# Will this change to a Trainium2 kernel pass its check?

The kernel runs 4 model parts in a row (deberta, fastc, griffin, zamba) on the 8 cores of one Trainium2 chip. It is written with Tile and Bass and kept as a source tree under src/, which a build step joins into one file. The check builds it, runs it in the instruction-level simulator with the race detector on, and compares the outputs with a reference. The source before the change passes.

## The change

~~~diff
--- a/src/deberta/qkv.py
+++ b/src/deberta/qkv.py
@@ -48,21 +48,22 @@
         nc.vector.tensor_tensor(out=k[f"keys_own{half}"][:], in0=ps, in1=bias, op=ALU.add).then_inc(k.dve, 1)
         done[(k.dve, v + 2 + half)] = [k[f"keys_own{half}"][:]]
     return p + 3, a, v + 3, g
-def queries(k, n, ws):
+def queries(k, n, half, ws):
     p, a, v, g = n
     nc, b8 = k.nc, k["stat"][:, 56:62]
-    nc.vector.tensor_scalar(out=b8, in0=k["cols0"][:, 6:12], scalar1=0.125, scalar2=None, op0=ALU.mult).then_inc(k.dve, 1)
-    nc.vector.wait_ge(k.dve, v + 1)
-    for half in range(2):
-        half_ready(k, WQ, half)
-        ps = by_feature(k, ws.view(FIRST + WQ, C, D), half, 0, T, 4 + half)
-        bias = b8[:, 3 * half : 3 * half + 3].unsqueeze(2).to_broadcast([128, 3, T])
-        nc.vector.wait_ge(k.pe, p + 1 + half)
-        for odd in range(2):
-            rows, first = slice(64 * odd, 64 * odd + 64), 6 * half + odd
-            out = k["qz"][rows, first : first + 5 : 2, :]
-            nc.vector.scalar_tensor_tensor(out=out, in0=ps[rows, :, ::-1], scalar=0.125, in1=bias[rows], op0=ALU.mult, op1=ALU.add).then_inc(k.dve, 1)
-    return p + 2, a, v + 5, g
+    if half == 0:
+        nc.vector.tensor_scalar(out=b8, in0=k["cols0"][:, 6:12], scalar1=0.125, scalar2=None, op0=ALU.mult).then_inc(k.dve, 1)
+        v += 1
+        nc.vector.wait_ge(k.dve, v)
+    half_ready(k, WQ, half)
+    ps = by_feature(k, ws.view(FIRST + WQ, C, D), half, 0, T, 4 + half)
+    bias = b8[:, 3 * half : 3 * half + 3].unsqueeze(2).to_broadcast([128, 3, T])
+    nc.vector.wait_ge(k.pe, p + 1)
+    for odd in range(2):
+        rows, first = slice(64 * odd, 64 * odd + 64), 6 * half + odd
+        out = k["qz"][rows, first : first + 5 : 2, :]
+        nc.vector.scalar_tensor_tensor(out=out, in0=ps[rows, :, ::-1], scalar=0.125, in1=bias[rows], op0=ALU.mult, op1=ALU.add).then_inc(k.dve, 1)
+    return p + 1, a, v + 2, g
 def values(k, n, ws, done):
     p, a, v, g = n
     nc, w = k.nc, ws.view(FIRST + WV, C, D)
--- a/src/deberta/sections.py
+++ b/src/deberta/sections.py
@@ -15,7 +15,7 @@
         k.pid_act, k.pid_sp = nc.scalar.partition_id(), nc.sync.partition_id()
         load.load_rows(k, done)
         nc.sync.wait_ge(k.got[0], 48)
-        for i, half in ((0, 1), (1, 0), (1, 1), (2, 0), (2, 1)):
+        for i, half in ((0, 1), (1, 0), (2, 0), (2, 1), (1, 1)):
             qkv.load(k, ws, i, half, w[i])
         load.load_bias(k, 0)
         done[(k.got[4], 48)] = [k["pos0"][:]]
@@ -23,8 +23,9 @@
         n = build_consts(k)
         n = qkv.turn_x(k, n)
         n = qkv.keys(k, n, ws, done)
-        n = qkv.queries(k, n, ws)
+        n = qkv.queries(k, n, 0, ws)
         n = qkv.values(k, n, ws, done)
+        n = qkv.queries(k, n, 1, ws)
         close(k, done, n, "ident twice rev ones ones32 half cols0 stat x16 xT qz vrows vrows2 w0 w1 w2 banks0 banks1 banks2 banks3")
     for half in range(2):
         gather(k, k[f"keys{half}"][:], k[f"keys_own{half}"][:], "R p m t -> S p R m t")
~~~

## Review

The diff splits queries in qkv.py into two halves, moves the second half behind values, and moves the load of (1, 1) to the end of its loop. This look reads qkv.py from the top: what do load, half_ready, by_feature and keys wait on, and which PSUM banks do they use?

~~~text
$ cat -n src/deberta/qkv.py | sed -n '1,80p'
1	from concourse import mybir
2	from src.deberta.config import C, D, EDGE, FIRST, OWN, T, WK, WQ, WV
3	ALU = mybir.AluOpType
4	VECTORS = 54
5	def turn_x(k, n):
6	    p, a, v, g = n
7	    nc, ps = k.nc, k.bank16(7)[:, 0 : C * T]
8	    nc.tensor.wait_ge(k.pool, g)
9	    nc.tensor.wait_ge(k.got[0], 48)
10	    for c in range(C):
11	        mm = nc.tensor.transpose(ps[:, c * T : c * T + T], k["x16"][0:T, c * 128 : c * 128 + 128], k["ident"][0:T, 0:T])
12	    mm.then_inc(k.pe, 1)
13	    nc.vector.wait_ge(k.pe, p + 1)
14	    nc.vector.tensor_copy(out=k["xT"][:], in_=ps.rearrange("p (c t) -> p c t", t=T)).then_inc(k.dve, 1)
15	    return p + 1, a, v + 1, g
16	def turn_vectors(k, p):
17	    nc, cols = k.nc, k.bank16(6)[:, 0:VECTORS]
18	    nc.tensor.wait_ge(k.got[1], 96)
19	    nc.tensor.transpose(cols, k["vrows"][0:VECTORS, :], k["ident"][0:VECTORS, 0:VECTORS]).then_inc(k.pe, 1)
20	    nc.vector.wait_ge(k.pe, p + 1)
21	    nc.vector.tensor_copy(out=k["cols0"][:, 0:VECTORS], in_=cols).then_inc(k.dve, 1)
22	def by_feature(k, w, half, lo, n, bank):
23	    ps = k.bank(bank)[:, 0 : 3 * n].rearrange("p (m t) -> p m t", t=n)
24	    for m in range(3):
25	        for c in range(C):
26	            f = (3 * half + m) * 128
27	            mm = k.nc.tensor.matmul(ps[:, m, :], lhsT=w[:, c, f : f + 128], rhs=k["xT"][:, c, lo : lo + n], start=c == 0, stop=c == C - 1)
28	    mm.then_inc(k.pe, 1)
29	    return ps
30	def half_ready(k, load, half):
31	    k.nc.tensor.wait_ge(k.got[8 + 2 * load + half], 16)
32	def load(k, ws, load, half, src):
33	    f = slice(384 * half, 384 * half + 384)
34	    dst = ws.view(FIRST + load, C, D)[:, :, f]
35	    k.nc.sync.dma_start(out=dst, in_=src[:, f].rearrange("(c p) n -> p c n", p=128)).then_inc(k.got[8 + 2 * load + half], 16)
36	def keys(k, n, ws, done):
37	    p, a, v, g = n
38	    nc = k.nc
39	    nc.tensor.wait_ge(k.dve, v)
40	    for half in range(2):
41	        half_ready(k, WK, half)
42	        ps = by_feature(k, ws.view(FIRST + WK, C, D), half, EDGE, OWN, half)
43	        if half == 0:
44	            turn_vectors(k, p + 1)
45	            nc.vector.wait_ge(k.dve, v + 1)
46	        bias = k["cols0"][:, 3 * half : 3 * half + 3].unsqueeze(2).to_broadcast([128, 3, OWN])
47	        nc.vector.wait_ge(k.pe, p + 1 + 2 * half)
48	        nc.vector.tensor_tensor(out=k[f"keys_own{half}"][:], in0=ps, in1=bias, op=ALU.add).then_inc(k.dve, 1)
49	        done[(k.dve, v + 2 + half)] = [k[f"keys_own{half}"][:]]
50	    return p + 3, a, v + 3, g
51	def queries(k, n, ws):
52	    p, a, v, g = n
53	    nc, b8 = k.nc, k["stat"][:, 56:62]
54	    nc.vector.tensor_scalar(out=b8, in0=k["cols0"][:, 6:12], scalar1=0.125, scalar2=None, op0=ALU.mult).then_inc(k.dve, 1)
55	    nc.vector.wait_ge(k.dve, v + 1)
56	    for half in range(2):
57	        half_ready(k, WQ, half)
58	        ps = by_feature(k, ws.view(FIRST + WQ, C, D), half, 0, T, 4 + half)
59	        bias = b8[:, 3 * half : 3 * half + 3].unsqueeze(2).to_broadcast([128, 3, T])
60	        nc.vector.wait_ge(k.pe, p + 1 + half)
61	        for odd in range(2):
62	            rows, first = slice(64 * odd, 64 * odd + 64), 6 * half + odd
63	            out = k["qz"][rows, first : first + 5 : 2, :]
64	            nc.vector.scalar_tensor_tensor(out=out, in0=ps[rows, :, ::-1], scalar=0.125, in1=bias[rows], op0=ALU.mult, op1=ALU.add).then_inc(k.dve, 1)
65	    return p + 2, a, v + 5, g
66	def values(k, n, ws, done):
67	    p, a, v, g = n
68	    nc, w = k.nc, ws.view(FIRST + WV, C, D)
69	    for half in range(2):
70	        f, ps = slice(384 * half, 384 * half + 384), k.bank(2 + half)[0:OWN, 0:384]
71	        half_ready(k, WV, half)
72	        for c in range(C):
73	            mm = nc.tensor.matmul(ps, lhsT=k["xT"][:, c, EDGE : EDGE + OWN], rhs=w[:, c, f], start=c == 0, stop=c == C - 1)
74	        mm.then_inc(k.pe, 1)
75	        nc.scalar.wait_ge(k.pe, p + 1 + half)
76	        nc.scalar.copy(out=k[f"values_own{half}"][0:OWN, :], in_=ps).then_inc(k.act, 1)
77	        done[(k.act, a + 1 + half)] = [k[f"values_own{half}"][:]]
78	    return p + 2, a + 2, v, g
~~~

qkv.py lines 16-78 show queries on banks 4 and 5, values on banks 2 and 3, keys on banks 0 and 1, turn_vectors on bank 6, and one k.got index per load and half. From the second hunk of the diff, this look reads sections.py: what surrounds the block, which load indices share k.got, and what follows it?

~~~text
$ cat -n src/deberta/sections.py | sed -n '1,62p'
1	from src.common.consts import build_consts
2	from src.common.exchange import gather, signal
3	from src.common.section import close, section
4	from src.common.vectors import load_rows
5	from src.deberta import attention, ffn, load, plan, qkv
6	from src.fastc import load as f_load
7	from src.fastc import plan as f_plan
8	from src.griffin import load as g_load
9	from src.zamba import load as z_load
10	def run(k, ws):
11	    nc, loads = k.nc, plan.loads(k.ins)
12	    with section(k, "d_keys") as done:
13	        w = [k.ins["deberta_w_" + name] for name in "kqv"]
14	        qkv.load(k, ws, 0, 0, w[0])
15	        k.pid_act, k.pid_sp = nc.scalar.partition_id(), nc.sync.partition_id()
16	        load.load_rows(k, done)
17	        nc.sync.wait_ge(k.got[0], 48)
18	        for i, half in ((0, 1), (1, 0), (1, 1), (2, 0), (2, 1)):
19	            qkv.load(k, ws, i, half, w[i])
20	        load.load_bias(k, 0)
21	        done[(k.got[4], 48)] = [k["pos0"][:]]
22	        f_load.load_small(k, done)
23	        n = build_consts(k)
24	        n = qkv.turn_x(k, n)
25	        n = qkv.keys(k, n, ws, done)
26	        n = qkv.queries(k, n, ws)
27	        n = qkv.values(k, n, ws, done)
28	        close(k, done, n, "ident twice rev ones ones32 half cols0 stat x16 xT qz vrows vrows2 w0 w1 w2 banks0 banks1 banks2 banks3")
29	    for half in range(2):
30	        gather(k, k[f"keys{half}"][:], k[f"keys_own{half}"][:], "R p m t -> S p R m t")
31	    for half in range(2):
32	        gather(k, k[f"values{half}"][:], k[f"values_own{half}"][0:96, :], "R (c i) f -> S (R i) c f", c=6)
33	    with section(k, "d_main") as done:
34	        nc.sync.wait_ge(k.scored, 1)
35	        for j in range(1, 4):
36	            load.load_bias(k, j)
37	        for i in range(3, 12):
38	            ws.load(i, loads[i], done)
39	        n = attention.attend(k, (0, 0, 0, 0))
40	        n = ffn.project(k, n, ws)
41	        f_plan.load_behind_deberta(k, ws, done, n)
42	        load_rows(k, k["vrows2"], g_load.rows(k) + z_load.rows(k), k.got[3])
43	        z_load.load_small(k, k.got[3])
44	        done[(k.got[3], 16 * 27)] = [k[name][:] for name in ("vrows2", "z_wdt", "z_heads")]
45	        n = ffn.normed(k, n)
46	        n = f_load.turn_small(k, n)
47	        n = ffn.ffn(k, n, ws)
48	        close(k, done, n, plan.MAIN + " " + f_plan.PREPARED + " ident rev ones half cols0 stat banks0 banks1 banks2 banks3")
49	    return signal(k, [k[name] for name in "pos0 pos1 pos2 pos3 row_bo row_bdown row_gm row_bm".split()])
~~~

sections.py lines 12-28 show the loads of d_keys, the calls of keys, queries and values, and one close at line 28; only gathers of keys and values follow before d_main. Line 3 imports close and section from src.common.section. How does close turn the counts n and the done entries into waits and releases there?

~~~text
$ cat -n src/common/section.py | sed -n '1,60p'
1	from contextlib import contextmanager
2	@contextmanager
3	def section(k, name):
4	    done = {}
5	    with k.tc.tile_critical(name=name, done=done):
6	        yield done
7	def close(k, done, n, names):
8	    tensors = [k[name] for name in names.split()]
9	    for sem, count in zip((k.pe, k.act, k.dve, k.pool), n):
10	        if count:
11	            done.setdefault((sem, count), []).extend(t[:] for t in tensors)
~~~

section.py lines 7-11 show that close registers each named tensor under all four final counts of n that are not zero. The half_ready wait (qkv.py line 31) and the load that it waits for (line 35) use k.got with 8 + 2 * load + half. Where in src is got used, and can another increment reach indices 8 to 13?

~~~text
$ grep -rnE '\bgot\b|WK\b.*=|\bFIRST =|scored' src
src/griffin/config.py:11:FIRST = 24
src/deberta/config.py:10:FIRST = 0
src/deberta/config.py:11:WK, WQ, WV, WO, UP, DOWN = 0, 1, 2, 3, 4, 8
src/deberta/sections.py:17:        nc.sync.wait_ge(k.got[0], 48)
src/deberta/sections.py:21:        done[(k.got[4], 48)] = [k["pos0"][:]]
src/deberta/sections.py:34:        nc.sync.wait_ge(k.scored, 1)
src/deberta/sections.py:42:        load_rows(k, k["vrows2"], g_load.rows(k) + z_load.rows(k), k.got[3])
src/deberta/sections.py:43:        z_load.load_small(k, k.got[3])
src/deberta/sections.py:44:        done[(k.got[3], 16 * 27)] = [k[name][:] for name in ("vrows2", "z_wdt", "z_heads")]
src/deberta/attention.py:15:            k.nc.vector.wait_ge(k.got[4 + h // 3], 48)
src/deberta/load.py:11:        nc.scalar.dma_start(out=k["x16"][row : row + n, :], in_=x[bass.ds(first, n), :]).then_inc(k.got[0], 16)
src/deberta/load.py:14:        nc.scalar.dma_start(out=k["vrows"][at : at + src.shape[0], :], in_=src).then_inc(k.got[1], 16)
src/deberta/load.py:16:        nc.scalar.dma_start(out=k[name][:], in_=k.ins["deberta_" + src].rearrange("(o f) -> o f", o=1)).then_inc(k.got[3], 16)
src/deberta/load.py:17:    done[(k.got[3], 16 * len(ROWS))] = [k[name][:] for name, _ in ROWS]
src/deberta/load.py:23:        nc.sync.dma_start(out=k[f"pos{j}"][T - row - n : T - row, :, :], in_=src).then_inc(k.got[4 + j], 16)
src/deberta/qkv.py:9:    nc.tensor.wait_ge(k.got[0], 48)
src/deberta/qkv.py:18:    nc.tensor.wait_ge(k.got[1], 96)
src/deberta/qkv.py:31:    k.nc.tensor.wait_ge(k.got[8 + 2 * load + half], 16)
src/deberta/qkv.py:35:    k.nc.sync.dma_start(out=dst, in_=src[:, f].rearrange("(c p) n -> p c n", p=128)).then_inc(k.got[8 + 2 * load + half], 16)
src/common/arena.py:22:        for name in ("scored", "topped", "exped", "turned", "copied0", "copied1", "mixed", "upped", "acted"):
src/common/arena.py:24:        self.got = [tc.alloc_semaphore(f"got{i}") for i in range(14)]
src/common/heads.py:17:        mm.then_inc(k.scored, 1)
src/common/heads.py:20:        nc.vector.wait_ge(k.scored, q + h + 1)
src/fastc/config.py:11:FIRST = 12
src/fastc/sections.py:34:        nc.sync.wait_ge(k.scored, 13)
src/fastc/load.py:12:    load = lambda out, src: nc.sync.dma_start(out=out, in_=src).then_inc(k.got[2], 16)
src/fastc/load.py:26:    done[(k.got[2], SMALL)] = [k[name][:] for name in ("vrows1", "f_rows", "edge", "fropein")]
src/zamba/config.py:10:FIRST = 28
~~~

The grep shows 14 got semaphores at arena.py line 24, indices 8 to 13 incremented at qkv.py line 35 and no other printed line; deberta/config.py line 11 gives K, Q, V as 0, 1, 2. Hazards left: PSUM bank overlap, the weight slots, stat columns 56-61, DVE counts. Where does arena.py place the tiles, banks and weight slots?

~~~text
$ cat -n src/common/arena.py | sed -n '1,75p'
1	from concourse import mybir
2	BF = mybir.dt.bfloat16
3	F32 = mybir.dt.float32
4	U8 = mybir.dt.uint8
5	SLOT = 9216
6	SLOTS = 12
7	RING = 0
8	CONST = RING + SLOT * SLOTS
9	GA = CONST + 4096
10	GB = GA + 24576
11	WORK = GB + 24576
12	LAST = WORK + 41312
13	END = WORK + 48896
14	class Kit:
15	    def __init__(self, tc, ins, outs, stack):
16	        self.tc, self.nc, self.ins, self.outs = tc, tc.nc, ins, outs
17	        self.base = -(-self.nc.sbuf_base // 32) * 32
18	        stack.enter_context(self.nc.sbuf_tensor("arena", [128, END], U8))
19	        self.ps = [self.nc.alloc_psum_tensor(f"banks{i}", [128, 1024], F32) for i in range(4)]
20	        self.t = {f"banks{i}": ps for i, ps in enumerate(self.ps)}
21	        self.pe, self.act, self.dve, self.pool = (tc.alloc_semaphore("count_" + n) for n in ("pe", "act", "dve", "pool"))
22	        for name in ("scored", "topped", "exped", "turned", "copied0", "copied1", "mixed", "upped", "acted"):
23	            setattr(self, name, tc.alloc_semaphore(name))
24	        self.got = [tc.alloc_semaphore(f"got{i}") for i in range(14)]
25	    def place(self, name, shape, dtype, offset):
26	        size = 4 if dtype == F32 else 2
27	        width = size
28	        for n in shape[1:]:
29	            width *= n
30	        assert offset % 32 == 0 and offset + width <= END, (name, offset, width)
31	        self.t[name] = self.nc.alloc_sbuf_tensor_at(name, list(shape), dtype, offset=self.base + offset)
32	        return self.t[name]
33	    def place_all(self, start, table):
34	        for name, shape, dtype in table:
35	            self.place(name, shape, dtype, start)
36	            width = 4 if dtype == F32 else 2
37	            for n in shape[1:]:
38	                width *= n
39	            start += -(-width // 32) * 32
40	        return start
41	    def __getitem__(self, name):
42	        return self.t[name]
43	    def bank(self, i):
44	        return self.ps[i // 2][:, (i % 2) * 512 : (i % 2) * 512 + 512]
45	    def bank16(self, i):
46	        return self.bank(i).bitcast(BF)
~~~

arena.py lines 19 and 43-46 show four PSUM tensors, each split in two 512-column banks, so banks 2, 3, 4, 5 are disjoint. place puts tiles at explicit offsets, so overlap is possible. From the names in the diff: where are qz, stat, xT, values_own, keys and the weight slots placed, and what else names them?

~~~text
$ grep -rnE '"qz"|"xT"|"stat"|values_own|keys_own|"x16"|def view|"w\{|f"w\{|place_all|tile_critical|def gather' src
src/griffin/gates.py:22:    def view(x, tile):
src/griffin/handover.py:8:    nc, st, y1 = k.nc, k["stat"], k["y1"][0:T, :]
src/griffin/plan.py:5:    k.place_all(GA, [("g_h", (128, 8, 4, PART), BF), *branches("s", 0), *branches("s", 1), ("g_x1", (128, 8, PART), BF)])
src/griffin/plan.py:6:    k.place_all(GB, [*branches("u", 0), *branches("u", 1)])
src/griffin/plan.py:7:    k.place_all(GB, [t for i in range(2) for t in ((f"g_x2{i}", (128, 8, M), BF), (f"g_ss8{i}", (8, M), F32))])
src/griffin/plan.py:8:    k.place_all(GB + 10240, [(f"g_hid0{m}", (128, 8, M), BF) for m in range(3)])
src/griffin/plan.py:9:    k.place_all(GA, [(f"g_hid1{m}", (128, 8, M), BF) for m in range(3)])
src/griffin/plan.py:10:    top = k.place_all(WORK + 34304, [("g_diaga", (128, TAPS, A), BF), ("g_diagb", (128, TAPS, B), BF), ("g_hs", (128, 4, PART), BF), ("g_xs", (128, 8, PART), BF), ("g_c", (128, 16), F32)])
src/griffin/plan.py:12:    end = k.place_all(WORK, OWN_TENSORS)
src/griffin/plan.py:14:    k.place_all(WORK, MLP_TENSORS)
src/griffin/plan.py:16:    k.place_all(LAST - 2048, [t for i in range(2) for t in ((f"y2T{i}", (128, M), BF), (f"y2rows{i}", (128, 2, 128), BF))])
src/deberta/sections.py:30:        gather(k, k[f"keys{half}"][:], k[f"keys_own{half}"][:], "R p m t -> S p R m t")
src/deberta/sections.py:32:        gather(k, k[f"values{half}"][:], k[f"values_own{half}"][0:96, :], "R (c i) f -> S (R i) c f", c=6)
src/deberta/plan.py:4:    k.place_all(GA, [*[(f"keys{i}", (128, 8, C // 2, OWN), BF) for i in range(2)], *[(f"values{i}", (128, C, D // 2), BF) for i in range(2)]])
src/deberta/plan.py:5:    k.place_all(GB, [(f"pos{j}", (128, 3, D), BF) for j in range(4)] + [(n, (1, D), BF) for n in ("row_bo", "row_bdown", "row_gm", "row_bm")])
src/deberta/plan.py:6:    k.place_all(LAST, [("stat", (128, 64), F32), ("y0", (128, D), BF), ("vrows", (128, 128), BF), ("vrows1", (128, 128), BF), ("vrows2", (128, 128), BF)])
src/deberta/plan.py:7:    end = k.place_all(WORK, OWN_TENSORS)
src/deberta/plan.py:11:    ("x16", (128, D), BF),
src/deberta/plan.py:12:    ("xT", (128, C, T), BF),
src/deberta/plan.py:13:    *[(f"keys_own{i}", (128, C // 2, OWN), BF) for i in range(2)],
src/deberta/plan.py:14:    *[(f"values_own{i}", (128, D // 2), BF) for i in range(2)],
src/deberta/plan.py:15:    ("qz", (128, H, T), BF),
src/deberta/attention.py:17:    heads.attend(k, 0, H, pair("keys"), pair("values"), k["qz"], pair("p"), pair("pt"), pair("s"), pos, T, between)
src/deberta/attention.py:19:        begin_rows(k, k.bank(i)[0:T, 0:w], k["x16"][0:T, lo : lo + w], k["row_bo"][:, lo : lo + w], k["ident"])
src/deberta/load.py:11:        nc.scalar.dma_start(out=k["x16"][row : row + n, :], in_=x[bass.ds(first, n), :]).then_inc(k.got[0], 16)
src/deberta/qkv.py:11:        mm = nc.tensor.transpose(ps[:, c * T : c * T + T], k["x16"][0:T, c * 128 : c * 128 + 128], k["ident"][0:T, 0:T])
src/deberta/qkv.py:14:    nc.vector.tensor_copy(out=k["xT"][:], in_=ps.rearrange("p (c t) -> p c t", t=T)).then_inc(k.dve, 1)
src/deberta/qkv.py:27:            mm = k.nc.tensor.matmul(ps[:, m, :], lhsT=w[:, c, f : f + 128], rhs=k["xT"][:, c, lo : lo + n], start=c == 0, stop=c == C - 1)
src/deberta/qkv.py:48:        nc.vector.tensor_tensor(out=k[f"keys_own{half}"][:], in0=ps, in1=bias, op=ALU.add).then_inc(k.dve, 1)
src/deberta/qkv.py:49:        done[(k.dve, v + 2 + half)] = [k[f"keys_own{half}"][:]]
src/deberta/qkv.py:53:    nc, b8 = k.nc, k["stat"][:, 56:62]
src/deberta/qkv.py:63:            out = k["qz"][rows, first : first + 5 : 2, :]
src/deberta/qkv.py:73:            mm = nc.tensor.matmul(ps, lhsT=k["xT"][:, c, EDGE : EDGE + OWN], rhs=w[:, c, f], start=c == 0, stop=c == C - 1)
src/deberta/qkv.py:76:        nc.scalar.copy(out=k[f"values_own{half}"][0:OWN, :], in_=ps).then_inc(k.act, 1)
src/deberta/qkv.py:77:        done[(k.act, a + 1 + half)] = [k[f"values_own{half}"][:]]
src/common/norm.py:20:        k.nc.vector.bn_stats(out=k["stat"][0 : x.shape[0], 6 * i : 6 * i + 6], in_=x).then_inc(k.dve, 1)
src/common/norm.py:24:    nc, s = k.nc, k["stat"]
src/common/norm.py:34:    nc, s, half = k.nc, k["stat"], width // 256
src/common/norm.py:69:    nc, s = k.nc, k["stat"]
src/common/section.py:5:    with k.tc.tile_critical(name=name, done=done):
(63 lines in all)
~~~

From tile_critical in section.py line 5: which library lines define tile_critical and its done argument?

~~~text
$ grep -rnE 'def tile_critical|tile_critical\(|done\b.*dict|done: ' lib/concourse
(library or docs, not printed)
~~~

The grep put qz, xT, x16 and the own tiles in a list from deberta/plan.py line 11, and stat at LAST in line 6; it was cut at 40 of 63 lines, so not every hit is printed. The library grep pointed to tile_rust.pyi lines 849-854. How does tile_critical treat the done counts there?

~~~text
$ cat -n lib/concourse/tile_rust.pyi | sed -n '845,922p'
(library or docs, not printed)
~~~

tile_rust.pyi lines 849-855 show just the signature of tile_critical, so how done counts order later work is still open. From the grep lines on deberta/plan.py: which offsets do qz, stat, the own tiles and the gather destinations take, and can a tile that values writes share bytes with xT, qz or stat?

~~~text
$ cat -n src/deberta/plan.py | sed -n '1,50p'
1	from src.common.arena import BF, F32, GA, GB, LAST, WORK
2	from src.deberta.config import C, D, FF, H, OWN, T
3	def place(k):
4	    k.place_all(GA, [*[(f"keys{i}", (128, 8, C // 2, OWN), BF) for i in range(2)], *[(f"values{i}", (128, C, D // 2), BF) for i in range(2)]])
5	    k.place_all(GB, [(f"pos{j}", (128, 3, D), BF) for j in range(4)] + [(n, (1, D), BF) for n in ("row_bo", "row_bdown", "row_gm", "row_bm")])
6	    k.place_all(LAST, [("stat", (128, 64), F32), ("y0", (128, D), BF), ("vrows", (128, 128), BF), ("vrows1", (128, 128), BF), ("vrows2", (128, 128), BF)])
7	    end = k.place_all(WORK, OWN_TENSORS)
8	    assert end <= LAST, end - WORK
9	    return end
10	OWN_TENSORS = [
11	    ("x16", (128, D), BF),
12	    ("xT", (128, C, T), BF),
13	    *[(f"keys_own{i}", (128, C // 2, OWN), BF) for i in range(2)],
14	    *[(f"values_own{i}", (128, D // 2), BF) for i in range(2)],
15	    ("qz", (128, H, T), BF),
16	    ("s0", (128, D), F32),
17	    ("s1", (128, D), F32),
18	    ("p0", (128, D), BF),
19	    ("p1", (128, D), BF),
20	    ("pt0", (128, C, T), BF),
21	    ("pt1", (128, C, T), BF),
22	    ("mix", (128, D), BF),
23	    ("mixT", (128, C, T), BF),
24	    ("norm", (128, D), BF),
25	    ("x1T", (128, C, T), BF),
26	    ("wide_gm", (128, D), F32),
27	    ("wide_bm", (128, D), F32),
28	    ("hidT", (128, FF // 128, T), BF),
29	]
30	MAIN = "x16 qz s0 s1 p0 p1 pt0 pt1 mix mixT norm x1T wide_gm wide_bm row_gm row_bm row_bo row_bdown hidT keys0 keys1 values0 values1 pos0 pos1 pos2 pos3 y0"
31	def loads(ins):
32	    w = lambda n: ins["deberta_w_" + n]
33	    out = [[("", 0, D, w(n)[:, :])] for n in ("k", "q", "v", "o")]
34	    out += [[("", 0, D, w("up")[:, D * j : D * j + D])] for j in range(4)]
35	    out += [[("", 0, D, w("down")[D * j : D * j + D, :])] for j in range(4)]
36	    return out
37	def columns(ins):
38	    v = lambda n: ins["deberta_" + n]
39	    return {"b_k": (0, v("b_k")), "b_q": (6, v("b_q")), "b_v": (12, v("b_v")), "g_a": (18, v("g_a")), "b_a": (24, v("b_a")), "b_up": (30, v("b_up"))}
~~~

plan.py lines 7 and 10-15 lay x16, xT, keys_own, values_own and qz one after another from WORK, with stat at LAST and gather destinations at GA, so values_own shares no bytes with xT, qz or stat. One open hazard is the release at close. Which docs lines say how tile_critical uses done and resets counts?

~~~text
$ grep -rnE 'done=|done\[|`done`|tile_critical.*(clear|reset|done|semaphore)|(clear|reset).*(critical|section)' docs
(library or docs, not printed)
~~~

Among the hits of the grep are 02-tile.md lines 135-175, on sections with done=: their values count from the entry of the section, and a tile listed under more than one key is released once each of its keys has been reached. What must each done count satisfy, and what does Tile demand of the order in a section?

~~~text
$ cat -n docs/trainium-docs/programming-models/02-tile.md | sed -n '133,180p'
(library or docs, not printed)
~~~

For a section with done=, 02-tile.md line 147 says that counts run from its entry and that a tile is done when all its keys are reached, and line 169 makes the kernel responsible, by its own waits and drains, for the order among the body's instructions; close uses final counts. Still open from sections.py line 23 and qkv.py line 34: do build_consts or view in src/common write stat, cols0 or qz, or retire slots?

~~~text
$ grep -rnE 'def view|def build_consts|memset|return self\.|return p|return n|"stat"|"cols0"|"qz"|iota|view\(|alloc_sbuf_tensor_at|return \(?[0-9]' src/common
src/common/norm.py:20:        k.nc.vector.bn_stats(out=k["stat"][0 : x.shape[0], 6 * i : 6 * i + 6], in_=x).then_inc(k.dve, 1)
src/common/norm.py:21:    return p, a, v + len(parts), g
src/common/norm.py:24:    nc, s = k.nc, k["stat"]
src/common/norm.py:31:    return p, a, v + 2, g + 1
src/common/norm.py:34:    nc, s, half = k.nc, k["stat"], width // 256
src/common/norm.py:44:    return p + 2, a, v + 2, g
src/common/norm.py:55:    return p, a + half, v + half, g
src/common/norm.py:66:    return p + 1, a + 1, v, g
src/common/norm.py:69:    nc, s = k.nc, k["stat"]
src/common/norm.py:77:    return p, a, v + 2 * len(parts), g
src/common/arena.py:31:        self.t[name] = self.nc.alloc_sbuf_tensor_at(name, list(shape), dtype, offset=self.base + offset)
src/common/arena.py:32:        return self.t[name]
src/common/arena.py:42:        return self.t[name]
src/common/arena.py:44:        return self.ps[i // 2][:, (i % 2) * 512 : (i % 2) * 512 + 512]
src/common/arena.py:46:        return self.bank(i).bitcast(BF)
src/common/stream.py:7:    def view(self, i, chunks, width):
src/common/stream.py:8:        return self.slots[i % SLOTS][:, 0 : chunks * width].rearrange("p (c n) -> p c n", n=width)
src/common/mlp.py:27:    return p + len(halves), a, v, g
src/common/consts.py:13:            ("cols0", (128, 128), F32),
src/common/consts.py:20:def build_consts(k):
src/common/consts.py:22:    nc.gpsimd.memset(ident, 0.0).then_inc(k.pool, 1)
src/common/consts.py:26:        nc.vector.memset(k[name][:], value).then_inc(k.dve, 1)
src/common/consts.py:27:    for name in ("vrows2", "qz"):
src/common/consts.py:28:        nc.vector.memset(k[name][:], 0.0).then_inc(k.dve, 1)
src/common/consts.py:32:    return 0, 0, 7, 2
src/common/vectors.py:14:    return p + 1, a, v + 1, g
src/common/heads.py:8:    nc, st = k.nc, k["stat"]
src/common/heads.py:74:    nc, st, per = k.nc, k["stat"], heads // 2
src/common/heads.py:83:    return p, a, v + 2, g
src/common/heads.py:95:    return p + 1, a, v + 1, g
~~~

The grep shows qz zeroed on DVE at consts.py lines 27-28, cols0 listed at consts.py line 13, start counts 0, 0, 7, 2 at line 32, and view as plain slot slicing at stream.py lines 7-8; no stat line in consts.py was printed.

## Verdict

1. The change splits queries by half, runs half 1 after values, and issues load (1, 1) last in its loop.
2. Counts. consts.py line 32 starts PE 0, ACT 0, DVE 7; turn_x gives PE 1, DVE 8; keys gives PE 4, DVE 11. Query half 0 ends at PE 5, DVE 14 (bias 12, two writes). Values ends at PE 7, ACT 2. Query half 1 waits for PE 8 and ends at DVE 16. The totals are the old ones, so close (section.py lines 9-11) lists true final values; keys_own keeps DVE 10 and 11 and values_own keeps ACT 1 and 2.
3. Loads. Each half has its own semaphore, got 8 to 13 (qkv.py lines 31 and 35), so a new issue order cannot satisfy another wait. The SP wait printed in d_keys is for got[0] (sections.py line 17), which the ACT loads of x16 raise (deberta/load.py line 11); no cycle was found.
4. PSUM. Values uses banks 2 and 3, queries 4 and 5; arena.py lines 43-44 keep them apart.
5. SBUF. plan.py lines 10-15 place values_own and qz apart. The qz memset (consts.py lines 27-28) precedes the PE wait for DVE 8 in keys, and DVE then waits for PE.
6. The weightiest risk is the bias b8 in stat columns 56 to 61: half 0 writes it and waits for DVE 12; half 1 follows on DVE, and values writes no stat. The bodies of load_small and load_rows were not read whole; a stat write there is unlikely. The outcome is likely a pass.

Forecast: passes.

## The check

~~~text
tile_stack_deberta_fastc_griffin_zamba.py: 46 modules, 1968 lines
Relative error of output 0 in the simulator: 3.781e-03
Relative error of output 1 in the simulator: 5.708e-03
Relative error of output 2 in the simulator: 8.386e-03
Relative error of output 3 in the simulator: 9.517e-03
1 passed
~~~

## What the pass rests on

The check passed, so the full run shows no hazard but not the reason. The wait of query half 1 for the PE count after values is the candidate for removal. From bank 5 in the diff: which lines of lib/concourse report a read of uninitialized memory, and do they name PSUM or the race detector?

~~~text
$ grep -rnE '[Uu]ninitialized (read|memory|PSUM|psum|data)|potentially conflicting with|class RaceCondition|detect_race_conditions' lib/concourse
(library or docs, not printed)
~~~

The printed lines gave a RaceCondition class at race_detector.pyi line 41 and did not show where uninitialized reads are reported or whether PSUM is covered. The patch lowers the PE count awaited by query half 1 from 8 to 7, the count that values ends on. Does DVE then read bank 5 before its own matmuls have finished, and which check objects?

In qkv.py, queries waits on DVE for k.pe at p + 1. For half 1 this is now 8, because values has taken counts 6 and 7, and it guards the read of bank 5 by the two qz writes. With p + 1 - half the wait is met at 7, by the last values matmul on bank 3. DVE should then read bank 5 while the half 1 matmuls still wait or run on PE. Half 0 keeps its wait for 5 unchanged.

~~~diff
--- a/src/deberta/qkv.py
+++ b/src/deberta/qkv.py
@@ -58,7 +58,7 @@
     half_ready(k, WQ, half)
     ps = by_feature(k, ws.view(FIRST + WQ, C, D), half, 0, T, 4 + half)
     bias = b8[:, 3 * half : 3 * half + 3].unsqueeze(2).to_broadcast([128, 3, T])
-    nc.vector.wait_ge(k.pe, p + 1)
+    nc.vector.wait_ge(k.pe, p + 1 - half)
     for odd in range(2):
         rows, first = slice(64 * odd, 64 * odd + 64), 6 * half + odd
         out = k["qz"][rows, first : first + 5 : 2, :]
~~~

The kernel should build, then fail in the simulator at the DVE read of bank 5 in queries half 1: likely an uninitialized PSUM read in banks2, otherwise a RaceCondition between that read and the PE matmuls.

~~~text
tile_stack_deberta_fastc_griffin_zamba.py: 46 modules, 1968 lines
E   concourse.bass_interp.WorkerFailure: Worker process crashed during simulation: 1 (exit code 1), 2 (exit code 1), 3 (exit code 1), 4 (exit code 1), 5 (exit code 1), 6 (exit code 1), 7 (exit code 1), 8 (exit code 1)
E   Worker 1 raised RuntimeError: Attempt to read data for psum tensor banks2 (id: 3) accessed memory that's uninitialized [len(self.mem_ids) = 4]
E   caused by RuntimeError: in instruction I-488: OpDebugInfo(OpDebugInfoData { op_name: None, tensorizer_id: None, filename: Some("tile_stack_deberta_fastc_griffin_zamba.py"), lineno: Some(720), bass_funcname: Some("deberta_qkv__queries"), kernel_name: Some("test_tile_stack_deberta_fastc_griffin_zamba:timed_kernel"), 
E   (The other workers' errors are in this exception's `raised`, and on stderr.)
1 failed
~~~

## Why

The changed kernel passes, as the verdict said. In src/deberta/sections.py the second call of queries starts from the counts that values returns, so DVE waits for k.pe at 8, the increment of that call's last matmul into bank 5. The try changed that wait alone, to 7, the count of the last matmul of values, which writes bank 3. The run then stopped in queries on an uninitialized read of banks2, the tensor that holds banks 4 and 5; the wait of half 0 stayed at 5. No run isolates the load order, the choice of banks or the got semaphores. In these runs the reads of bank 5 held when DVE waited for the count of the matmuls that fill it, and failed with the wait one count lower.

Read before the verdict: src/deberta/qkv.py:1-80, src/deberta/sections.py:1-62, src/common/section.py:1-60, src/common/arena.py:1-75, lib/concourse/tile_rust.pyi:845-922, src/deberta/plan.py:1-50, docs/trainium-docs/programming-models/02-tile.md:133-180.
